# Will this change to a Trainium2 kernel pass its check?

The kernel runs 3 model parts in a row (mamba780, stable3, mt5d) on the 8 cores of one Trainium2 chip. It is written with Tile and Bass and kept as a source tree under src/, which a build step joins into one file. The check builds it, runs it in the instruction-level simulator with the race detector on, and compares the outputs with a reference. The source before the change passes.

## The change

~~~diff
--- a/src/common/stream.py
+++ b/src/common/stream.py
@@ -7,7 +7,7 @@
         self.flight = DEPTH
     def enter(self, done):
         self.counts, self.done = [0] * DEPTH, done
-    def load(self, tensor, out, source, run=None):
+    def load(self, tensor, out, source):
         slot = self.issued % DEPTH
         sem = self.ring[slot]
         if self.counts[slot]:
@@ -15,7 +15,7 @@
         before = (self.issued - self.flight) % DEPTH
         if self.flight < DEPTH and self.counts[before]:
             self.nc.sync.wait_ge(self.ring[before], self.counts[before])
-        self.nc.sync.dma_start(out=out, in_=source, **({"max_dma_last_dim": run} if run else {})).then_inc(sem, 16)
+        self.nc.sync.dma_start(out=out, in_=source).then_inc(sem, 16)
         self.issued += 1
         self.counts[slot] += 16
         self.done[(sem, self.counts[slot])] = [tensor[:]]
--- a/src/schedule.py
+++ b/src/schedule.py
@@ -68,7 +68,7 @@
     x.gather(m.y0[:], m.y[:], "R p c -> S p R c")
     nc.gpsimd.dma_start(out=by_core(outs[0][:, :]), in_=m.y0[:])
     with g.section("turn b"):
-        turns.turn("ADADADADADA")
+        turns.turn("ADADADADADADAD")
 def stable(g, m, s, t, at, x, ins, outs, turns):
     nc = g.nc
     with g.section("attention"):
@@ -97,8 +97,7 @@
         scores.rows(g, s, at, 0, scored[0])
         scores.scores(g, s, at, 1)
         scored.append(at.scored)
-        turns.turn("AAA")
-        scores.scores(g, s, at, 2, turns.free)
+        scores.scores(g, s, at, 2)
         softmax.powers(g, s, at, 0)
         scores.rows(g, s, at, 1, scored[1])
         softmax.weights(g, s, at, 0)
--- a/src/stable3/load.py
+++ b/src/stable3/load.py
@@ -12,7 +12,7 @@
     for i, tile in enumerate(p.w):
         for j, name in enumerate(("w_q", "w_k", "w_v")):
             rows = ins["stable3_" + name].rearrange("(p k) c -> p k c", k=c.KT)[:, c.GROUP * i:c.GROUP * (i + 1), :]
-            g.stream.load(tile, tile[:, j], rows, run=256)
+            g.stream.load(tile, tile[:, j], rows)
 def cache(g, tiles, source, loads=range(2 * c.PAIRS // c.IN_TILE)):
     tickets = []
     for first in (c.IN_LOAD * i for i in loads):
--- a/src/stable3/scores.py
+++ b/src/stable3/scores.py
@@ -1,8 +1,8 @@
 from src.stable3 import config as c
-def scores(g, p, at, n, turned=()):
+def scores(g, p, at, n):
     nc, pe, dve = g.nc, g.pe, g.dve
     banks = g.arena.pairs[n % 2]
-    for ready in [*at.qb.values(), *turned]:
+    for ready in at.qb.values():
         nc.tensor.wait_ge(*ready)
     if n == 1:
         nc.tensor.wait_ge(g.act.sem, at.k_raw)
~~~

## Review

The diff moves three steps of turns.turn from before scores(…, 2), where they are "AAA", to the end of the "turn b" section, where they are "DAD", and drops the turns.free waits of scores(…, 2). What does src/schedule.py show about the order of sections, the arguments of each turn call, and what is built around the changed hunks?

~~~text
$ cat -n src/schedule.py | sed -n '1,80p'
1	from types import SimpleNamespace
2	from concourse import mybir
3	import concourse.bass as bass
4	from src.common import consts
5	from src.common.clock import warm
6	from src.common.tables import EXP_TANH, LOG_EXP, switch
7	from src.mamba780 import conv, decay, finish, gate, links, mix
8	from src.mamba780 import load as m_load
9	from src.mamba780 import norm as m_norm
10	from src.mt5d import add_out, cross_attention, forward, own_attention, prepare, source
11	from src.mt5d import load as t_load
12	from src.mt5d import norm as t_norm
13	from src.stable3 import config as sc
14	from src.stable3 import keys, masks, out, project, queries, scores, softmax, values
15	from src.stable3 import load as s_load
16	from src.stable3 import norm as s_norm
17	Engine = mybir.EngineType
18	ORDERED = {Engine.PE, Engine.Activation, Engine.DVE, Engine.Pool}
19	INT32 = mybir.dt.int32
20	def by_core(columns):
21	    return columns.rearrange("t (r c) -> t r c", r=8)
22	def mamba(g, m, s, t, at, x, ins, outs, turns):
23	    nc = g.nc
24	    with g.section("mamba in"):
25	        at.x = g.stream.vectors("m_x", nc.scalar, [(m.x, m.x[:], ins["mamba780_x"][:, :])])
26	        at.early = g.stream.vectors("m_early", nc.scalar, m_load.early(m, ins))
27	        at.rows = g.stream.vectors("rows", nc.scalar, g.vectors.loads)
28	        at.pid = nc.sync.partition_id()
29	        at.late = g.stream.vectors("m_late", nc.sync, m_load.late(m, ins, at.pid))
30	        at.w_pair = g.stream.vectors("m_pair", nc.sync, m_load.pair(m, ins))
31	        m_load.gate(g, m, ins, at)
32	        m_load.weights(g, m, ins, at, at.pid)
33	        s_load.cache(g, s.k, ins["stable3_k_past"], range(1))
34	        s_vectors = g.stream.vectors("s_vectors", nc.sync, s_load.vectors(s, ins))
35	        s_load.cache(g, s.k, ins["stable3_k_past"], range(1, 12))
36	        s_load.projections(g, s, ins)
37	        switch(g, LOG_EXP)
38	        at.ready = consts.build(g)
39	        at.cleared = links.clear(g, m)
40	        queries.clear(g, s)
41	        masks.masks(g, s, at)
42	        s_norm.constants(g, s, s_vectors)
43	        conv.diagonals(g, m, at, range(3, 5), at.early, 7)
44	        m_norm.norm(g, m, at)
45	        decay.steps(g, m, at)
46	        warm(g, 5, 4)
47	        switch(g, EXP_TANH)
48	        conv.diagonals(g, m, at, range(0, 3), at.late, 6)
49	        at.pair = conv.conv(g, m, at, m.w_pair, at.w_pair, (3, 2), (4, 5))
50	        decay.fade(g, m, at)
51	        at.vectors = g.vectors.turn(g, at.rows, 7)
52	        gate.gate(g, m, at)
53	        links.links(g, m, at)
54	        conv.skips(g, m, at)
55	        at.val = conv.conv(g, m, at, m.w_val, at.w_val, (0, 3), (6, 7))
56	        warm(g, 5, 5)
57	        links.weighted(g, m, at)
58	        warm(g, 5, 3)
59	        mix.mix(g, m, at)
60	        warm(g, 5, 3)
61	        mix.parts(g, m, at)
62	        switch(g, LOG_EXP)
63	    x.deal(m.every[:].bitcast(INT32), m.mine[:].bitcast(INT32), "R p S c -> S p R c")
64	    with g.section("turn a"):
65	        turns.turn("ADADADADADADADAD")
66	    with g.section("mamba out"):
67	        finish.finish(g, m, at)
68	    x.gather(m.y0[:], m.y[:], "R p c -> S p R c")
69	    nc.gpsimd.dma_start(out=by_core(outs[0][:, :]), in_=m.y0[:])
70	    with g.section("turn b"):
71	        turns.turn("ADADADADADA")
72	def stable(g, m, s, t, at, x, ins, outs, turns):
73	    nc = g.nc
74	    with g.section("attention"):
75	        own = s_load.residual(g, s, m.y0, nc.gpsimd.partition_id())
76	        s_norm.stats(g, s, at, m.y0)
77	        warm(g, 2, 14, m.y0)
78	        s_norm.norm(g, s, at, m.y0)
79	        warm(g, 2, 6)
80	        project.project(g, s, at)
~~~

The file shows turns.turn in section "turn a" with sixteen letters and in "turn b" with eleven, the latter fourteen after the change. From the second hunk of src/schedule.py: what stands between the changed lines and the end of stable, and where are turns and arena constructed?

~~~text
$ cat -n src/schedule.py | sed -n '80,150p'
80	        project.project(g, s, at)
81	        v_loads = s_load.cache(g, s.v, ins["stable3_v_past"], range(8))
82	        nc.sync.wait_ge(*own)
83	        nc.sync.wait_ge(g.pe.sem, at.h_read)
84	        v_loads += s_load.cache(g, s.v, ins["stable3_v_past"], range(8, 12))
85	        s_load.head_weights(g, s, ins, at.pid)
86	        for names, tiles in ((("w_q", "w_k", "w_v"), (t.wq, t.wk, t.wv)), (("w_ck", "w_cv", "w_cq"), (t.wck, t.wcv, t.wcq))):
87	            t_load.heads(g, ins, at.pid, names, tiles)
88	        s_load.rest_weights(g, s, ins, at.pid)
89	        values.clear(g, s, at)
90	        project.turn(g, s, at)
91	        project.product(g, s, at)
92	        queries.queries(g, s, at)
93	        scores.scores(g, s, at, 0)
94	        scored = [at.scored]
95	        project.spread(g, s, at)
96	        softmax.new_scores(g, s, at)
97	        scores.rows(g, s, at, 0, scored[0])
98	        scores.scores(g, s, at, 1)
99	        scored.append(at.scored)
100	        turns.turn("AAA")
101	        scores.scores(g, s, at, 2, turns.free)
102	        softmax.powers(g, s, at, 0)
103	        scores.rows(g, s, at, 1, scored[1])
104	        softmax.weights(g, s, at, 0)
105	        softmax.powers(g, s, at, 1)
106	        scores.rows(g, s, at, 2, at.scored)
107	        softmax.weights(g, s, at, 1)
108	        softmax.powers(g, s, at, 2)
109	        softmax.weights(g, s, at, 2)
110	        nc.sync.wait_ge(g.pe.sem, at.scored)
111	        t_load.rows(g, ins, "mem", t.mem)
112	        values.values(g, s, at, v_loads, 0)
113	        values.values(g, s, at, v_loads, 1)
114	        values.new_weights(g, s, at)
115	        values.values(g, s, at, v_loads, 2)
116	        values.finish(g, s, at)
117	    x.gather(s.every[:, :32 * sc.B].rearrange("p (r h b) -> p r h b", r=8, h=sc.HEADS), s.mix[:], "R p h b -> S p R h b")
118	    src = source.Source(g, t)
119	    with g.section("source"):
120	        prepare.prepare(g, t)
121	        src.turn("ADADAD")
122	    with g.section("head out"):
123	        span = slice(0, sc.HEAD_OUT)
124	        out.add(g, s.y_head, s.x_head, 2, span, out.multiply(g, s, s.wo_head, 2, span))
125	    x.gather(t.x[:], s.y_head[:], "R p c -> S p R c")
126	    with g.section("source keys"):
127	        src.keys(0)
128	        src.keys(1)
129	    return src
130	def decoder(g, s, t, at, x, ins, outs, src):
131	    nc = g.nc
132	    every1, every2 = (e[:].rearrange("p (r t) -> p r t", r=8) for e in (t.every1, t.every2))
133	    with g.section("own attention"):
134	        t_norm.norm(g, t, at, t.x, 0)
135	        nc.sync.wait_ge(g.pe.sem, g.pe.n)
136	        t_load.out_weights(g, ins, "w_o", t.wo)
137	        own_attention.projections(g, t, at)
138	        own_attention.scores(g, t, at)
139	        src.values()
140	        own_attention.mix(g, t, at)
141	    x.gather(every1, t.mix[:], "R p t -> S p R t")
142	    with g.section("clock a"):
143	        warm(g, 7, 13)
144	    mid, tail = slice(0, sc.MID_OUT), slice(sc.MID_OUT, sc.REST_OUT)
145	    with g.section("cross attention"):
146	        halves = add_out.add_out(g, t, at, t.every1, t.wo, t.x, t.x1)
147	        nc.sync.wait_ge(g.pe.sem, at.added)
148	        t_load.out_weights(g, ins, "w_co", t.wco)
149	        for name, tile in (("w_gate", t.wg), ("w_up", t.wu), ("w_down", t.wd)):
150	            t_load.rows(g, ins, name, tile)
~~~

The section "turn b" in src/schedule.py holds the lengthened letter string, so its reader matters. From the name turns in the diff: where is the class with the method turn defined, and where do free, arena.pairs and k_raw appear across src?

~~~text
$ grep -rnE 'turns|Turns|def turn\b|\.free\b|arena\b|k_raw|max_dma_last_dim' src
src/main.py:2:from src.common.arena import Arena
src/main.py:25:        arena = Arena(nc, stack)
src/main.py:26:        g = Program(tc, arena, Consts(arena.rest), Vectors(arena.rest), Stream(tc))
src/main.py:27:        m, s = MambaPlan(arena), StablePlan(arena)
src/main.py:28:        t = DecoderPlan(arena, s.spare, s.gaps)
src/stable3/norm.py:2:from src.common.arena import BF16
src/stable3/norm.py:39:        ps = g.arena.bank(bank)
src/stable3/norm.py:50:    g.finished(y0, p.mean, p.h, p.rstd, p.gain, p.ht, k.ident, g.arena.pairs[0], g.arena.pairs[2], g.arena.pairs[3])
src/stable3/queries.py:1:from src.common.arena import BF16
src/stable3/queries.py:14:        ps = g.arena.bank(bank, BF16)[:, :2 * c.HEADS * c.B]
src/stable3/queries.py:25:    g.finished(p.q, p.qb, k.ident, g.arena.pairs[0], g.arena.pairs[2])
src/stable3/values.py:17:    ps = g.arena.bank(6)[:c.B, :c.HEADS]
src/stable3/values.py:22:    g.finished(p.p_spread, p.by_pair, p.p_new, p.by_head, p.new_diag, k.ident32, g.arena.pairs[3])
src/stable3/values.py:25:    mix = g.arena.bank(5)[:, :c.HEADS * c.B].rearrange("p (h b) -> p b h", h=c.HEADS)
src/stable3/values.py:38:    g.finished(p.pb, *p.v[2 * n:2 * n + 2], g.arena.pairs[2])
src/stable3/values.py:41:    mix = g.arena.bank(5)[:c.HEAD, :c.HEADS * c.B].rearrange("p (h b) -> p h b", h=c.HEADS)
src/stable3/values.py:48:    g.finished(p.v_new, p.new_diag, p.mix, g.arena.pairs[2])
src/stable3/project.py:11:            last = nc.tensor.matmul(g.arena.bank(2 + i)[:c.B, :c.OWN], p.ht[:, kt, :], tile[:, i, kt % c.GROUP, :],
src/stable3/project.py:14:    g.finished(p.ht, *p.w, *g.arena.pairs[1:3])
src/stable3/project.py:15:def turn(g, p, at):
src/stable3/project.py:18:    at.k_raw = act.up(nc.scalar.copy(p.k_raw[:].rearrange("p h e -> p (h e)"), g.arena.bank(3)[:c.B, :c.OWN]))
src/stable3/project.py:19:    at.v_kept = act.up(nc.scalar.copy(p.v_new[:], g.arena.bank(4)[:c.B, :c.OWN]))
src/stable3/project.py:21:    at.turned = rotate(g, p, nc.vector, dve, g.arena.bank(2)[:c.B, :c.OWN].rearrange("p (h e) -> p h e", h=c.HEADS), p.q[:, :, c.PAD:c.PAD + c.HEAD], 0)
src/stable3/project.py:22:    g.finished(p.q, p.k_raw, p.v_new, p.turn, p.straight, p.swap, *g.arena.pairs[1:3])
src/stable3/project.py:34:    nc.gpsimd.wait_ge(act.sem, at.k_raw)
src/stable3/project.py:35:    turned = rotate(g, p, nc.gpsimd, pool, p.k_raw[:], p.k_new[:], 1)
src/stable3/project.py:39:    g.finished(p.q, p.k_raw, p.k_new, p.turn, p.straight, p.swap, p.product)
src/stable3/plan.py:1:from src.common.arena import BF16, F32
src/stable3/plan.py:20:            ("ht", [128, c.KT, c.B], BF16), ("q", [c.B, c.HEADS, 2 * c.PAD + c.HEAD], BF16), ("k_new", [c.B, c.HEADS, c.HEAD], BF16), ("straight", [c.B, 2, c.HEADS, 2 * c.ROT], F32), ("swap", [c.B, 2, c.HEADS, 2, c.ROT], F32), ("k_raw", [c.B, c.HEADS, c.HEAD], F32),
src/stable3/scores.py:4:    banks = g.arena.pairs[n % 2]
src/stable3/scores.py:8:        nc.tensor.wait_ge(g.act.sem, at.k_raw)
src/stable3/scores.py:23:    banks = g.arena.pairs[n % 2]
src/stable3/softmax.py:7:    ps = g.arena.bank(4)[:, :c.THIRDS]
src/stable3/softmax.py:13:    g.finished(p.s_spread, p.third, p.new, p.by_side, p.mask, g.arena.pairs[2])
src/stable3/out.py:5:    ps = g.arena.bank(bank)[:, :cols.stop - cols.start]
src/stable3/out.py:9:    g.finished(p.every, weights, g.arena.pairs[bank // 2])
src/stable3/out.py:13:    g.dve.up(g.nc.vector.tensor_tensor(y[:, cols], g.arena.bank(bank)[:c.B, :cols.stop - cols.start], x[:, cols], Alu.add))
src/stable3/out.py:14:    g.finished(y, x, g.arena.pairs[bank // 2])
src/stable3/keys.py:1:from src.common.arena import BF16
src/stable3/keys.py:6:        self.g, self.p, self.count, self.free, self.open = g, p, 0, [None, None], None
(156 lines in all)
~~~

The grep points to src/stable3/keys.py line 6, whose constructor sets free to two empty entries and count and open as well; the grep stopped at 40 of 156 lines, so it gave no complete lists. How does the turn method there use its letters, banks, waits and the counters of free?

~~~text
$ cat -n src/stable3/keys.py | sed -n '1,50p'
1	from src.common.arena import BF16
2	from src.common.clock import warm
3	from src.stable3 import config as c
4	class Keys:
5	    def __init__(self, g, p):
6	        self.g, self.p, self.count, self.free, self.open = g, p, 0, [None, None], None
7	    def turn(self, engines, warm_bank=None):
8	        g = self.g
9	        nc, pe, act, dve = g.nc, g.pe, g.act, g.dve
10	        if self.open is not g.open:
11	            self.open, self.free = g.open, [None, None]
12	        start = self.count // c.TURNS
13	        for letter in engines:
14	            tile, at = self.p.k[self.count // c.TURNS], self.count % c.TURNS
15	            flat = tile[:, 1024 * at:1024 * at + 1024]
16	            side = self.count % 2
17	            ps = g.arena.bank(6 + side, BF16)
18	            if self.free[side]:
19	                nc.tensor.wait_ge(*self.free[side])
20	            for i in range(8):
21	                last = nc.tensor.transpose(ps[:, 128 * i:128 * i + 128], flat[:, 128 * i:128 * i + 128], g.consts.ident[:])
22	            done = pe.up(last)
23	            if warm_bank is not None:
24	                warm(g, warm_bank, 2)
25	            count, engine, copy = (act, nc.scalar, nc.scalar.copy) if letter == "A" else (dve, nc.vector, nc.vector.tensor_copy)
26	            engine.wait_ge(pe.sem, done)
27	            self.free[side] = count.sem, count.up(copy(flat, ps))
28	            self.count += 1
29	        g.finished(g.consts.ident, g.arena.pairs[3], *self.p.k[start:-(-self.count // c.TURNS)])
~~~

The grep shows banks taken from pairs[n % 2] at lines 4 and 23 of src/stable3/scores.py, and a wait on k_raw at line 8. From the diff hunk on that file: which tiles do the matmuls read, which waits order each bank reuse and which ones lose cover without the turned entries?

~~~text
$ cat -n src/stable3/scores.py | sed -n '1,50p'
1	from src.stable3 import config as c
2	def scores(g, p, at, n, turned=()):
3	    nc, pe, dve = g.nc, g.pe, g.dve
4	    banks = g.arena.pairs[n % 2]
5	    for ready in [*at.qb.values(), *turned]:
6	        nc.tensor.wait_ge(*ready)
7	    if n == 1:
8	        nc.tensor.wait_ge(g.act.sem, at.k_raw)
9	    elif n == 2:
10	        nc.tensor.wait_ge(dve.sem, at.st[0])
11	    for i in range(c.IN_THIRD):
12	        pair = c.IN_THIRD * n + i
13	        tile, done = p.k[pair // c.IN_TILE], 0
14	        for j, (first, shifts) in enumerate(c.CUTS):
15	            count, chunk, col = len(shifts), 128 * (5 * (pair % c.IN_TILE) + j), 64 * i + 8 * first
16	            last = nc.tensor.matmul(banks[:, col:col + 8 * count], tile[:, chunk:chunk + 128], p.qb[:, done:done + count, :, 2 * pair:2 * pair + 2],
17	                                    start=(i % 8, j) == (0, 0), stop=(i % 8, j) == (7, 4), skip_group_check=True)
18	            done += count
19	    at.scored = pe.up(last)
20	    g.finished(p.qb, *p.k[2 * n:2 * n + 2], banks)
21	def rows(g, p, at, n, scored):
22	    nc, pe, dve = g.nc, g.pe, g.dve
23	    banks = g.arena.pairs[n % 2]
24	    nc.vector.wait_ge(pe.sem, scored)
25	    for quarter in range(4):
26	        quad = slice(32 * quarter, 32 * quarter + 32)
27	        src = banks[quad, :].rearrange("p (i s a l q) -> p q a s i l", s=c.LOW, a=2, l=2, q=2)[:, quarter // 2, quarter % 2]
28	        at.st[n] = dve.up(nc.vector.transpose(p.st[quad, n, :], src))
29	    g.finished(p.st, banks)
~~~

The section calls around turn letters come from g.section, and src/main.py line 26 builds g as Program with Stream(tc), while lines 27 and 28 build the plans. How does main import and order the sections, build turns and call mamba and stable?

~~~text
$ cat -n src/main.py | sed -n '1,60p'
1	from contextlib import ExitStack
2	from src.common.arena import Arena
3	from src.common.consts import Consts
4	from src.common.exchange import ALL, Exchange
5	from src.common.section import Program
6	from src.common.stream import Stream
7	from src.common.vectors import Vectors
8	from src.mamba780.plan import Plan as MambaPlan
9	from src.mt5d.plan import Plan as DecoderPlan
10	from src.schedule import ORDERED, run
11	from src.stable3.plan import Plan as StablePlan
12	CORES = ("core_a", "core_b", "hbm")
13	def input_shard_spec():
14	    cols, rows = (None, CORES), (CORES, None)
15	    return {
16	        "mamba780_w_z": cols, "mamba780_w_dt": cols, "mamba780_w_o": rows,
17	        "mamba780_dt_bias": (CORES,), "mamba780_a_log": (CORES,), "mamba780_skip": (CORES,), "mamba780_g_o": (CORES,),
18	        "stable3_w_q": cols, "stable3_w_k": cols, "stable3_w_v": cols,
19	        "stable3_k_past": (None, CORES, None, None), "stable3_v_past": (None, CORES, None, None),
20	        "mt5d_w_gate": cols, "mt5d_w_up": cols, "mt5d_w_down": rows,
21	    }
22	def tile_stack_mamba780_stable3_mt5d_kernel(tc, ins, outs):
23	    nc = tc.nc
24	    with ExitStack() as stack:
25	        arena = Arena(nc, stack)
26	        g = Program(tc, arena, Consts(arena.rest), Vectors(arena.rest), Stream(tc))
27	        m, s = MambaPlan(arena), StablePlan(arena)
28	        t = DecoderPlan(arena, s.spare, s.gaps)
29	        inboxes = [m.every, m.y0, s.every, t.x, t.rests, t.every1, t.every2, t.every3, t.last]
30	        stack.enter_context(nc.allow_non_contiguous_dma(reason="vectors along the partitions"))
31	        stack.enter_context(tc.manual_schedule(engines=ORDERED))
32	        cc = stack.enter_context(tc.collective(replica_groups=ALL, shared_outs=[i[:] for i in inboxes], sems=len(inboxes)))
33	        run(g, m, s, t, Exchange(cc), ins, outs)
~~~

Line 27 of src/main.py builds StablePlan, but main shows no Keys and no section order, as run is imported from src/schedule.py. Lines 5 to 6 of src/stable3/scores.py gave the tensor queue a wait on the scalar queue's last copies, now gone. From softmax.new_scores, powers and weights in src/schedule.py: who writes bank 4 and waits on which counts?

~~~text
$ cat -n src/stable3/softmax.py | sed -n '1,60p'
1	from concourse import mybir
2	from src.stable3 import config as c
3	Act, Alu, Axis = mybir.ActivationFunctionType, mybir.AluOpType, mybir.AxisListType
4	def new_scores(g, p, at):
5	    nc, pe, act, dve = g.nc, g.pe, g.act, g.dve
6	    at.mask = dve.up(nc.vector.tensor_scalar(p.mask[:], p.by_side[:].unsqueeze(1).unsqueeze(3).to_broadcast([128, c.LOW, 2, 16]), -c.HIDE, c.HIDE, Alu.mult, Alu.add))
7	    ps = g.arena.bank(4)[:, :c.THIRDS]
8	    nc.tensor.wait_ge(act.sem, at.v_kept)
9	    nc.tensor.wait_ge(dve.sem, at.s_spread)
10	    done = pe.up(nc.tensor.matmul(ps, p.s_spread[:].rearrange("p q a i l -> p (q a i l)"), p.third[:], start=True, stop=True))
11	    nc.scalar.wait_ge(pe.sem, done)
12	    at.new = act.up(nc.scalar.copy(p.new[:], ps))
13	    g.finished(p.s_spread, p.third, p.new, p.by_side, p.mask, g.arena.pairs[2])
14	def powers(g, p, at, n):
15	    nc, act, dve = g.nc, g.act, g.dve
16	    one = slice(n, n + 1)
17	    nc.vector.wait_ge(dve.sem, max(at.st[n], at.mask))
18	    nc.vector.wait_ge(act.sem, at.new)
19	    top = dve.up(nc.vector.tensor_tensor_reduce(p.st[:, n, :], p.st[:, n, :], p.mask[:].rearrange("p s l i -> p (s l i)"), 1.0, p.new[:, one],
20	                                                Alu.add, Alu.max, p.top[:, one]))
21	    nc.vector.wait_ge(dve.sem, top)
22	    shift = dve.up(nc.vector.tensor_scalar(p.shift_by[:, one], p.top[:, one], -c.SCALE, None, Alu.mult))
23	    nc.scalar.wait_ge(dve.sem, shift)
24	    act.up(nc.scalar.activation(p.e[:, n, :], p.st[:, n, :], Act.Exp, bias=p.shift_by[:, one], scale=c.SCALE, accum_out=p.total[:, one]))
25	    at.powers[n] = act.up(nc.scalar.activation(p.p_new[:, one], p.new[:, one], Act.Exp, bias=p.shift_by[:, one], scale=c.SCALE))
26	    g.finished(p.top, p.st, p.mask, p.shift_by, p.e, p.total, p.p_new, p.new)
27	def weights(g, p, at, n):
28	    nc, act, dve, pool = g.nc, g.act, g.dve, g.pool
29	    one = slice(n, n + 1)
30	    nc.vector.wait_ge(act.sem, at.powers[n])
31	    total = dve.up(nc.vector.tensor_tensor(p.total[:, one], p.total[:, one], p.p_new[:, one], Alu.add))
32	    nc.vector.wait_ge(dve.sem, total)
33	    inverse = dve.up(nc.vector.reciprocal(p.inverse[:, one], p.total[:, one]))
34	    nc.vector.wait_ge(dve.sem, inverse)
35	    scaled = dve.up(nc.vector.tensor_scalar(p.p[:, n, :], p.e[:, n, :], p.inverse[:, one], None, Alu.mult))
36	    at.p_new = dve.up(nc.vector.tensor_tensor(p.p_new[:, one], p.p_new[:, one], p.inverse[:, one], Alu.mult))
37	    nc.vector.wait_ge(dve.sem, scaled)
38	    nc.vector.wait_ge(pool.sem, at.pb_zero)
39	    for quarter in range(4):
40	        quad = slice(32 * quarter, 32 * quarter + 32)
41	        at.pb[n] = dve.up(nc.vector.transpose(p.pb[quad, n, :, :, 2 * quarter:2 * quarter + 2], p.p[quad, n, :].rearrange("p (s x) -> p s x", s=c.LOW)))
42	    g.finished(p.e, p.total, p.p_new, p.inverse, p.p, p.pb)
~~~

Lines 18 to 19 of src/stable3/project.py, printed by the grep, show scalar copies from banks 3 and 4 inside attention, with k_raw counted before v_kept. From at.k_raw in the diff: which tiles, banks and counts do project, turn, product and spread leave for the scores that follow?

~~~text
$ cat -n src/stable3/project.py | sed -n '1,60p'
1	from concourse import mybir
2	from src.stable3 import config as c
3	Act, Alu, Axis = mybir.ActivationFunctionType, mybir.AluOpType, mybir.AxisListType
4	def project(g, p, at):
5	    nc, pe, act, dve = g.nc, g.pe, g.act, g.dve
6	    nc.tensor.wait_ge(dve.sem, at.ht_dve)
7	    nc.tensor.wait_ge(act.sem, at.ht_act)
8	    for kt in range(c.KT):
9	        tile = p.w[kt // c.GROUP]
10	        for i in range(3):
11	            last = nc.tensor.matmul(g.arena.bank(2 + i)[:c.B, :c.OWN], p.ht[:, kt, :], tile[:, i, kt % c.GROUP, :],
12	                                    start=kt == 0, stop=kt == c.KT - 1)
13	    at.qkv = pe.up(last)
14	    g.finished(p.ht, *p.w, *g.arena.pairs[1:3])
15	def turn(g, p, at):
16	    nc, pe, act, dve = g.nc, g.pe, g.act, g.dve
17	    nc.scalar.wait_ge(pe.sem, at.qkv)
18	    at.k_raw = act.up(nc.scalar.copy(p.k_raw[:].rearrange("p h e -> p (h e)"), g.arena.bank(3)[:c.B, :c.OWN]))
19	    at.v_kept = act.up(nc.scalar.copy(p.v_new[:], g.arena.bank(4)[:c.B, :c.OWN]))
20	    nc.vector.wait_ge(pe.sem, at.qkv)
21	    at.turned = rotate(g, p, nc.vector, dve, g.arena.bank(2)[:c.B, :c.OWN].rearrange("p (h e) -> p h e", h=c.HEADS), p.q[:, :, c.PAD:c.PAD + c.HEAD], 0)
22	    g.finished(p.q, p.k_raw, p.v_new, p.turn, p.straight, p.swap, *g.arena.pairs[1:3])
23	def rotate(g, p, engine, count, source, out, i):
24	    shape = [c.B, c.HEADS, 2 * c.ROT]
25	    count.up(engine.tensor_tensor(p.straight[:, i], source[:, :, :2 * c.ROT], p.turn[:, 0, :].unsqueeze(1).to_broadcast(shape), Alu.mult))
26	    for s in range(2):
27	        sin = p.turn[:, 1, c.ROT * s:c.ROT * (s + 1)].unsqueeze(1).to_broadcast([c.B, c.HEADS, c.ROT])
28	        crossed = count.up(engine.tensor_tensor(p.swap[:, i, :, s, :], source[:, :, c.ROT * (1 - s):c.ROT * (2 - s)], sin, Alu.mult))
29	    count.up(engine.tensor_copy(out[:, :, 2 * c.ROT:], source[:, :, 2 * c.ROT:]))
30	    engine.wait_ge(count.sem, crossed)
31	    return count.up(engine.tensor_tensor(out[:, :, :2 * c.ROT], p.straight[:, i], p.swap[:, i].rearrange("p h s r -> p h (s r)"), Alu.add))
32	def product(g, p, at):
33	    nc, act, dve, pool = g.nc, g.act, g.dve, g.pool
34	    nc.gpsimd.wait_ge(act.sem, at.k_raw)
35	    turned = rotate(g, p, nc.gpsimd, pool, p.k_raw[:], p.k_new[:], 1)
36	    nc.gpsimd.wait_ge(pool.sem, turned)
37	    nc.gpsimd.wait_ge(dve.sem, at.turned)
38	    at.product = pool.up(nc.gpsimd.tensor_tensor(p.product[:], p.q[:, :, c.PAD:c.PAD + c.HEAD], p.k_new[:], Alu.mult))
39	    g.finished(p.q, p.k_raw, p.k_new, p.turn, p.straight, p.swap, p.product)
40	def spread(g, p, at):
41	    nc, dve = g.nc, g.dve
42	    nc.vector.wait_ge(g.pool.sem, at.product)
43	    summed = dve.up(nc.vector.tensor_reduce(p.s_new[:], p.product[:], Axis.X, Alu.add))
44	    nc.vector.wait_ge(dve.sem, summed)
45	    shape = [c.B, 2, 16, 2]
46	    new = p.s_new[:].rearrange("p (a l) -> p a l", a=2).unsqueeze(2).to_broadcast(shape)
47	    for q in range(2):
48	        at.s_spread = dve.up(nc.vector.tensor_tensor(p.s_spread[:, q], p.by_seq[:, q].unsqueeze(1).unsqueeze(3).to_broadcast(shape), new, Alu.mult))
49	    g.finished(p.product, p.s_new, p.s_spread, p.by_seq)
~~~

Lines 10 to 11 of src/stable3/keys.py reset free when turn finds that g.open has changed, and src/main.py line 5 imports Program from src/common/section.py. What does a section wait on at its opening, and what does g.finished do to the k tiles and banks that now cross into attention?

~~~text
$ cat -n src/common/section.py | sed -n '1,60p'
1	class Count:
2	    def __init__(self, tc, name):
3	        self.sem, self.n = tc.alloc_semaphore(name), 0
4	    def up(self, instruction):
5	        instruction.then_inc(self.sem, 1)
6	        self.n += 1
7	        return self.n
8	class Program:
9	    def __init__(self, tc, arena, consts, vectors, stream):
10	        self.tc, self.nc, self.arena, self.consts, self.vectors, self.stream = tc, tc.nc, arena, consts, vectors, stream
11	        self.pe, self.act, self.dve, self.pool = (Count(tc, n) for n in ("pe", "act", "dve", "pool"))
12	        self.open = None
13	    def section(self, name):
14	        return Section(self, name)
15	    def finished(self, *tensors):
16	        for count in (self.pe, self.act, self.dve, self.pool):
17	            if count.n:
18	                self.open.done.setdefault((count.sem, count.n), []).extend(t[:] for t in tensors)
19	class Section:
20	    def __init__(self, program, name):
21	        self.program, self.done = program, {}
22	        self.guard = program.tc.tile_critical(name=name, done=self.done)
23	    def __enter__(self):
24	        p = self.program
25	        for count in (p.pe, p.act, p.dve, p.pool):
26	            count.n = 0
27	        p.open = self
28	        p.stream.enter(self.done)
29	        self.guard.__enter__()
30	        return self
31	    def __exit__(self, *error):
32	        self.program.open = None
33	        return self.guard.__exit__(*error)
~~~

Section opening resets the counts and hands done to tile_critical; lines printed do not show its waits. Open: tile bounds of turns 27 to 29, their waits in tile_critical, DMA descriptors without run, and other callers of the removed parameters. From run, Keys and TURNS: what values and callers does the whole of src/ list?

~~~text
$ grep -rnE 'run=|max_dma_last_dim|\bTURNS\b|\bIN_TILE\b|\bIN_LOAD\b|\bPAIRS\b|\bGROUP =|\bKT\b.*= |\bIN_THIRD =|DEPTH|flight|Keys\(|turns\.|\.scores\(|turned=|pb_zero|w_q|\("w"|"k",|\bp\.w\b' src
src/main.py:18:        "stable3_w_q": cols, "stable3_w_k": cols, "stable3_w_v": cols,
src/stable3/config.py:2:PAIRS = B // 2
src/stable3/config.py:5:KT = D // 128
src/stable3/config.py:6:GROUP = 4
src/stable3/config.py:17:THIRDS, IN_THIRD = 3, 16
src/stable3/config.py:21:IN_TILE = 8
src/stable3/config.py:22:IN_LOAD = 4
src/stable3/config.py:23:TURNS = IN_TILE * ROW // 1024
src/stable3/values.py:7:    at.pb_zero = pool.up(nc.gpsimd.memset(p.pb[:], 0.0))
src/stable3/values.py:29:        if pair % c.IN_LOAD == 0:
src/stable3/values.py:30:            nc.tensor.wait_ge(*tickets[pair // c.IN_LOAD])
src/stable3/values.py:31:        tile = p.v[pair // c.IN_TILE]
src/stable3/values.py:33:            first, edge = c.ROW * (pair % c.IN_TILE) + c.HEAD * s, (pair % c.IN_LOAD, s) == (c.IN_LOAD - 1, c.LOW - 1)
src/stable3/project.py:9:        tile = p.w[kt // c.GROUP]
src/stable3/project.py:14:    g.finished(p.ht, *p.w, *g.arena.pairs[1:3])
src/stable3/plan.py:9:        self.k = [keys.take(f"s_k{i}", [128, c.IN_TILE * c.ROW], BF16) for i in range(c.PAIRS // c.IN_TILE)]
src/stable3/plan.py:10:        self.v = [values.take(f"s_v{i}", [128, c.IN_TILE * c.ROW], BF16) for i in range(c.PAIRS // c.IN_TILE)]
src/stable3/scores.py:2:def scores(g, p, at, n, turned=()):
src/stable3/scores.py:13:        tile, done = p.k[pair // c.IN_TILE], 0
src/stable3/scores.py:15:            count, chunk, col = len(shifts), 128 * (5 * (pair % c.IN_TILE) + j), 64 * i + 8 * first
src/stable3/load.py:12:    for i, tile in enumerate(p.w):
src/stable3/load.py:13:        for j, name in enumerate(("w_q", "w_k", "w_v")):
src/stable3/load.py:15:            g.stream.load(tile, tile[:, j], rows, run=256)
src/stable3/load.py:16:def cache(g, tiles, source, loads=range(2 * c.PAIRS // c.IN_TILE)):
src/stable3/load.py:18:    for first in (c.IN_LOAD * i for i in loads):
src/stable3/load.py:19:        tile, at = tiles[first // c.IN_TILE][:].rearrange("p (m x) -> p m x", x=c.ROW), first % c.IN_TILE
src/stable3/load.py:20:        rows = source[2 * first:2 * (first + c.IN_LOAD)].rearrange("(m q) h (hi lo) e -> (q h hi) m (lo e)", q=2, lo=c.LOW)
src/stable3/load.py:21:        tickets.append(g.stream.load(tiles[first // c.IN_TILE], tile[:, at:at + c.IN_LOAD, :], rows))
src/stable3/softmax.py:38:    nc.vector.wait_ge(pool.sem, at.pb_zero)
src/stable3/keys.py:12:        start = self.count // c.TURNS
src/stable3/keys.py:14:            tile, at = self.p.k[self.count // c.TURNS], self.count % c.TURNS
src/stable3/keys.py:29:        g.finished(g.consts.ident, g.arena.pairs[3], *self.p.k[start:-(-self.count // c.TURNS)])
src/mamba780/config.py:2:KT = D // 128
src/schedule.py:65:        turns.turn("ADADADADADADADAD")
src/schedule.py:71:        turns.turn("ADADADADADA")
src/schedule.py:86:        for names, tiles in ((("w_q", "w_k", "w_v"), (t.wq, t.wk, t.wv)), (("w_ck", "w_cv", "w_cq"), (t.wck, t.wcv, t.wcq))):
src/schedule.py:93:        scores.scores(g, s, at, 0)
src/schedule.py:98:        scores.scores(g, s, at, 1)
src/schedule.py:100:        turns.turn("AAA")
src/schedule.py:101:        scores.scores(g, s, at, 2, turns.free)
(54 lines in all)
~~~

The removed keyword max_dma_last_dim, passed to nc.sync.dma_start in the old src/common/stream.py, has no printed meaning yet, and src/common/section.py hands done to tile_critical. Where in lib/concourse do the removed DMA keyword and tile_critical stand, and does any default or limit replace the old run of 256?

~~~text
$ grep -rnE 'max_dma_last_dim|def tile_critical|class TileCritical' lib/concourse
(library or docs, not printed)
~~~

The lib grep points to lib/concourse/tile_rust.pyi lines 297, 849 and 1127 for tile_critical, and bass_core_rust.pyi line 749 gives a parameter of the DMA keyword's name a default constant of unprinted value. In src, plan.py line 9 sizes each k tile by IN_TILE and ROW. What does tile_critical promise about done entries and tiles crossing sections?

~~~text
$ cat -n lib/concourse/tile_rust.pyi | sed -n '846,915p'
(library or docs, not printed)
~~~

The lines show tile_critical accepting semaphore-count keys with lists of accesses, but state no ordering rule, so boundary waits remain unread. The DMA default's value also remains unread. The 54-line grep printed 40 lines, leaving its other callers partly unshown. Does the changed kernel pass its check?

## Verdict

1. The change moves turns 27 to 29 from attention to "turn b" (16+11=27 turns precede them), drops their waits in scores(…, 2), and drops run=256.
2. Key tiles, the heaviest risk: previously turns.free, reset in attention by keys.py lines 10 to 11, held the ACT counts of the last two "A" copies there, and the tensor queue waited on them before its reads. Now the section boundary may. keys.py line 29 registers the tiles through the last one turned, and section.py lines 15 to 18 file them under the final ACT and DVE counts. scores.py reads them in attention, and scores 0 and 1 already have no turned waits, so the boundary likely orders these too. Its rule was not read: open, weighed low.
3. Inside "turn b", keys.py lines 18 to 19 and 26 to 27 keep the bank alternation and the transpose before each copy. The cache loads of the key tiles are issued in "mamba in"; their arrival also rests on the boundary.
4. Banks: scores(…, 2) rewrites pairs[0]; rows(0) reads it, and scores.py line 10 waits on st[0]. Bank 4 keeps its v_kept wait at softmax.py line 8. Bank 3 keeps k_raw at scores.py line 8.
5. Softmax names its own waits, lines 17, 18, 23 and 30. Counts restart per section (section.py lines 25 to 26), and removed increments shift later tickets consistently.
6. The DMA keeps source, destination and increment of 16; the default limit's value is unread, likely affecting only splitting. Other users of run were not fully listed: open, unlikely.
No hazard fires on the lines read.

Forecast: passes.

## The check

~~~text
tile_stack_mamba780_stable3_mt5d.py: 43 modules, 1545 lines
Relative error of output 0 in the simulator: 3.768e-03
Relative error of output 1 in the simulator: 4.823e-03
Relative error of output 2 in the simulator: 7.775e-03
1 passed
~~~

## What the pass rests on

The check printed a pass with the relative errors of three outputs, so no hazard fired, but not why. Step 2 of the trace rests on the done entries of line 29 in src/stable3/keys.py. Which pages of docs say what tile_critical does with a tensor listed in done, and with one that is left out?

~~~text
$ grep -rnE 'tile_critical|done=' docs
(library or docs, not printed)
~~~

The rule for done was not in the stub lines read at 849 of lib/concourse/tile_rust.pyi, which held a signature and no prose. Where in lib/concourse/tile.py do tile_critical and its done argument stand with a description of the waits at the boundary?

~~~text
$ grep -rnE 'tile_critical|\bdone\b' lib/concourse/tile.py
(library or docs, not printed)
~~~

The docs grep points to docs/trainium-docs/programming-models/02-tile.md lines 118 to 160, on sections with and without done=. What happens to a tile listed too early, and what if a listing is absent?

~~~text
$ cat -n docs/trainium-docs/programming-models/02-tile.md | sed -n '116,166p'
(library or docs, not printed)
~~~

The docs lines describe the edge of a section with done=: code after it that depends on what the body did with a listed tile waits for that tile's value, a tile listed under more than one key needs every key reached, and where done= omits a tensor that the body writes, whatever touches it waits for everything earlier. The choice to test is the section that holds the last three turns. Does putting them back into attention, without their waits, race?

The safety of the dropped turned waits rests on turns 27 to 29 closing in "turn b", before attention opens, since, by those docs lines, code after a section with done= that depends on what the body did with a listed tile waits for the tile's value. Between two instructions of one body Tile puts no wait of its own. With these turns back in attention as "AAA" before scores(…, 2), the scalar copies rewrite parts of s.k[5] while the tensor matmuls read it; qb and st[0] do not follow those copies. Keys line 19 covers just the first copy, through the third turn. The race detector should report an unordered write and read of that tile.

~~~diff
--- a/src/schedule.py
+++ b/src/schedule.py
@@ -68,7 +68,7 @@
     x.gather(m.y0[:], m.y[:], "R p c -> S p R c")
     nc.gpsimd.dma_start(out=by_core(outs[0][:, :]), in_=m.y0[:])
     with g.section("turn b"):
-        turns.turn("ADADADADADADAD")
+        turns.turn("ADADADADADA")
 def stable(g, m, s, t, at, x, ins, outs, turns):
     nc = g.nc
     with g.section("attention"):
@@ -97,6 +97,7 @@
         scores.rows(g, s, at, 0, scored[0])
         scores.scores(g, s, at, 1)
         scored.append(at.scored)
+        turns.turn("AAA")
         scores.scores(g, s, at, 2)
         softmax.powers(g, s, at, 0)
         scores.rows(g, s, at, 1, scored[1])
~~~

Data race: the build passes and the race detector then stops the run with a RaceCondition on s_k5, between a scalar copy of turn 28 or 29 and a tensor matmul of scores(…, 2).

~~~text
tile_stack_mamba780_stable3_mt5d.py: 43 modules, 1546 lines
E   concourse.bass_interp.WorkerRaceCondition: Worker process crashed during simulation: 1 (exit code 1), 2 (exit code 1), 3 (exit code 1), 4 (exit code 1), 5 (exit code 1), 6 (exit code 1), 7 (exit code 1), 8 (exit code 1)
E   Worker 1 raised bass_rust.RaceCondition: Single-core race (core 0)
E   READ(timed_kernel/s_k5_160) without proper synchronization with prior op WRITE(timed_kernel/s_k5_160) which is Activation instruction #72, but this READ is only synchronized with Activation instructions through #71.
E   Prior Instruction I-1636 : ACT TensorCopy wait:S[pe]>=74 out=[dt.bfloat16@timed_kernel/s_k5_160_set+3072:[[5120, 128], [1, 1024]]] in=[dt.bfloat16@pair3_set:[[2048, 128], [1, 1024]]]  update:S[act]++1 layer=timed_kernel
E   Current Instruction I-1715 :  PE Matmult out=[dt.float32@pair0_set+816:[[1024, 128], [1, 16]]] in=[dt.bfloat16@timed_kernel/s_qb_210_set+3928:[[4608, 128], [96, 8], [1, 2]], dt.bfloat16@timed_kernel/s_k5_160_set+3072:[[5120, 128], [1, 128]]] start_tensor_calc=False stop_tensor_calc=False tile_size=(128, 128) tile_position=(0, 0)  layer=timed_kernel
E   Prior WRITE AP: PhysicalAccessPattern(ap=[[5120, 128], [1, 1024]], offset=3072, dtype=dt.bfloat16, dynamic_ap_info=None, memref='timed_kernel/s_k5_160', memsetref='timed_kernel/s_k5_160_set', shape_register=None, bass_ap=None)
E   Current READ AP: PhysicalAccessPattern(ap=[[5120, 128], [1, 128]], offset=3072, dtype=dt.bfloat16, dynamic_ap_info=None, memref='timed_kernel/s_k5_160', memsetref='timed_kernel/s_k5_160_set', shape_register=None, bass_ap=None)
E   Shadow view of prior WRITE:1463
E   Shadow view of current READ:1424
E   Prior Instruction Traceback:
E     File "test_sim_stack_mamba780_stable3_mt5d.py", line 1161, in test_tile_stack_mamba780_stable3_mt5d
E       _rtest()
E     File "test_sim_stack_mamba780_stable3_mt5d.py", line 867, in test_tile_stack_mamba780_stable3_mt5d
E       _ret = tile_stack_mamba780_stable3_mt5d_kernel(tc, ins, outs)
E     File "src/main.py:33, in tile_stack_mamba780_stable3_mt5d_kernel
E       schedule__run(g, m, s, t, common_exchange__Exchange(cc), ins, outs)
E     File "src/schedule.py:188, in schedule__run
E       src = schedule__stable(g, m, s, t, at, x, ins, outs, turns)
E     File "src/schedule.py:100, in schedule__stable
E       turns.turn("AAA")
E     File "src/stable3/keys.py:27, in turn
E       self.free[side] = count.sem, count.up(copy(flat, ps))
E   Current Instruction Traceback:
E     File "test_sim_stack_mamba780_stable3_mt5d.py", line 1161, in test_tile_stack_mamba780_stable3_mt5d
E       _rtest()
E     File "test_sim_stack_mamba780_stable3_mt5d.py", line 867, in test_tile_stack_mamba780_stable3_mt5d
E       _ret = tile_stack_mamba780_stable3_mt5d_kernel(tc, ins, outs)
E     File "src/main.py:33, in tile_stack_mamba780_stable3_mt5d_kernel
E       schedule__run(g, m, s, t, common_exchange__Exchange(cc), ins, outs)
E     File "src/schedule.py:188, in schedule__run
E       src = schedule__stable(g, m, s, t, at, x, ins, outs, turns)
E     File "src/schedule.py:101, in schedule__stable
E       stable3_scores__scores(g, s, at, 2)
E     File "src/stable3/scores.py:16, in stable3_scores__scores
E       last = nc.tensor.matmul(banks[:, col:col + 8 * count], tile[:, chunk:chunk + 128], p.qb[:, done:done + count, :, 2 * pair:2 * pair + 2],
E   caused by RuntimeError: in instruction I-1715: OpDebugInfo(OpDebugInfoData { op_name: None, tensorizer_id: None, filename: Some("tile_stack_mamba780_stable3_mt5d.py"), lineno: Some(1086), bass_funcname: Some("stable3_scores__scores"), kernel_name: Some("test_tile_stack_mamba780_stable3_mt5d:timed_kernel"), 
E   (The other workers' errors are in this exception's `raised`, and on stderr.)
1 failed
~~~

## Why

The changed src/schedule.py makes the last three turns in "turn b", a section that closes before attention opens; scores(…, 2), in attention, then reads s_k5 without turned waits. Line 29 of src/stable3/keys.py hands s_k5 to g.finished, which lists it in done; by 02-tile.md, code after a section with done= that depends on what the body did with a listed tile waits for that tile's value. The try put "AAA" back into attention without the turned waits, and a RaceCondition named a tensor matmul's read of s_k5 at offset 3072 against Activation copy #72. The runs do not isolate the listing from other orders, such as the tensor waits at project.py lines 6 and 7. Here the last three turns held in a section before attention, or in attention with turned waits, and failed in attention without them.

Read before the verdict: src/schedule.py:1-80, src/schedule.py:80-150, src/stable3/keys.py:1-50, src/stable3/scores.py:1-50, src/main.py:1-60, src/stable3/softmax.py:1-60, src/stable3/project.py:1-60, src/common/section.py:1-60, lib/concourse/tile_rust.pyi:846-915.
